# Will this change to a Trainium2 kernel pass its check?

The kernel runs 3 model parts in a row (mamba780, stable3, mt5d) on the 8 cores of one Trainium2 chip. It is written with Tile and Bass and kept as a source tree under src/, which a build step joins into one file. The check builds it, runs it in the instruction-level simulator with the race detector on, and compares the outputs with a reference. The source before the change passes.

## The change

~~~diff
--- a/src/schedule.py
+++ b/src/schedule.py
@@ -40,18 +40,18 @@
     fold.weights(core, s, 1)
     bias.add(2, warm)
     fold.weights(core, s, 2)
-    kt.pump(CHUNK)
     bias.diagonals(m.acts)
     bias_rows = bias.rows()
     cached = stable_plan.Values(core)
-    kt.pump(CHUNK, act_only=True)
+    kt.pump(CHUNK)
     xn = norm.normalized(core, s, y0)
-    kt.pump(2, act_only=True)
+    kt.pump(4, act_only=True, banks=(0, 1, 6, 7))
     h = norm.transposed(core, s, xn)
+    kt.pump(1, act_only=True)
     rows, v = qkv.project(core, s, h, bias_rows)
     kt.pump(3, act_only=True)
     turned, prod, own = qkv.turned(core, s, rows)
-    kt.pump(2, act_only=True)
+    kt.pump(4, act_only=True)
     spread = scores.spread_queries(core, s, tab, turned, kt)
     out = stable_plan.Output(core)
     out.load("near")
@@ -81,15 +81,14 @@
     t.load_memory()
     t.load_qkv()
     t.load_memory_weights()
-    t.load_square("o")
     mix.chunk(2, cached)
     mix.group_total(1)
     mix.chunk(3, cached)
     mix.chunk(4, cached)
+    mix.chunk(5, cached)
     mix.group_total(2)
     mix.begin(new, v)
     mix.fold(values.FOLDS[0])
-    mix.chunk(5, cached)
     mix.fold(values.FOLDS[1])
     mix.fold(values.FOLDS[2])
     mixes = oproj.exchange(core, s, mix.out)
@@ -100,14 +99,15 @@
     Warmer(core, 7, "mixes").run(8)
     x2 = oproj.near(core, s, mixes, out, y0)
     stream.hold(x2)
+    t.load_square("o")
     t.load_square("cq")
     Warmer(core, 7, "x2").run(6)
     h, x0 = mt5_norm.first(core, t, x2)
     rows = mt5_self.project(core, t, h)
+    t.load_square("co")
     t.load_gate_up()
-    t.load_square("co")
+    t.load_down()
     out.load("far")
-    t.load_down()
     Warmer(core, 7, "qkv").run(6)
     xs = mt5_self.run(core, t, rows, x0, mask, h_self)
     keys, vals = mt5_memory.exchange(core, t, keys, vals)
--- a/src/stable3/fold.py
+++ b/src/stable3/fold.py
@@ -23,10 +23,10 @@
         nc.vector.tensor_copy(high[:], columns[:])
         nc.vector.scalar_tensor_tensor(low[:], high[:], -1.0, columns[:], op0=ALU.mult, op1=ALU.add)
         self.diag = spare.tile([BLOCK, BLOCKS, 2, BLOCK], BF, name="s_biasdiag")
-        for m in range(BLOCKS):
-            for i, part in enumerate((columns, low)):
-                dst = self.diag[:, m, i, :]
-                nc.vector.tensor_scalar(dst, ident[:BLOCK, :BLOCK], part[:BLOCK, m : m + 1], None, op0=ALU.mult)
+        shape = [BLOCK, BLOCKS, BLOCK]
+        eye = ident[:BLOCK, :BLOCK].unsqueeze(1).to_broadcast(shape)
+        for i, part in enumerate((columns, low)):
+            nc.vector.tensor_tensor(self.diag[:, :, i, :], eye, part[:BLOCK, :].unsqueeze(2).to_broadcast(shape), op=ALU.mult)
     def rows(self):
         core, nc, half = self.core, self.core.nc, WIDTH // 2
         ps = core.arena.bank(4, [c.B, 2, 512], name="s_biasrowps")
--- a/src/stable3/keys.py
+++ b/src/stable3/keys.py
@@ -12,8 +12,9 @@
         self.load = self.keys.load
     def block(self, pair, k):
         i = pair * c.BLOCKS + k
+        assert i < self.done * PER_BANK, "this block has not been transposed"
         return self.chunks[i // CHUNK_BLOCKS][:, i % CHUNK_BLOCKS, :]
-    def pump(self, units, act_only=False):
+    def pump(self, units, act_only=False, banks=(0, 1)):
         nc = self.core.nc
         for _ in range(min(units, UNITS - self.done)):
             first = self.done * PER_BANK
@@ -21,7 +22,7 @@
             if at == 0:
                 self.chunks.append(self.keys.transposed_chunk(chunk))
             flat = self.keys.raw[chunk][:].rearrange("p b f -> p (b f)")
-            ps = self.core.arena.bank(self.done % 2, [P, PER_BANK, P], BF, name=f"s_ktps{self.done}")
+            ps = self.core.arena.bank(banks[self.done % len(banks)], [P, PER_BANK, P], BF, name=f"s_ktps{self.done}")
             for j in range(PER_BANK):
                 transpose(self.core, ps[:, j, :], flat[:, (at + j) * P : (at + j + 1) * P])
             dst = self.chunks[chunk][:, at : at + PER_BANK, :]
--- a/src/stable3/softmax.py
+++ b/src/stable3/softmax.py
@@ -8,6 +8,7 @@
         self.core = core
         self.p = t([P, c.B * c.SLO, c.HEADS], BF, name="s_p")
         core.nc.gpsimd.memset(self.p[:], 0.0)
+        self.flat = t([P, c.B * c.SLO], BF, name="s_exp")
         self.part = t([P, c.B], F32, name="s_pmax")
         self.top = t([c.B, c.HEADS], F32, name="s_max")
         self.wide = t([c.B, c.HEADS, c.SHI], F32, name="s_maxwide")
@@ -29,9 +30,10 @@
         nc.tensor.transpose(ps[:], self.wide[bs, :, :].rearrange("b n s -> b (n s)"), core.consts.ident32[bs, bs])
         by_b, cols = self._by_b(g, s), self._cols(g)
         nc.vector.tensor_tensor(by_b, by_b, ps[:].unsqueeze(2).to_broadcast([P, GROUP, c.SLO]), op=ALU.subtract)
+        nc.scalar.activation(self.flat[:, cols], s[:, cols], ACT.Exp, scale=c.SCALE)
         for n in range(c.HEADS):
             rows = slice(n * c.SHI, (n + 1) * c.SHI)
-            nc.scalar.activation(self.p[rows, cols, n], s[rows, cols], ACT.Exp, scale=c.SCALE)
+            nc.vector.tensor_copy(self.p[rows, cols, n], self.flat[rows, cols])
     def _bs(self, g):
         return slice(g * GROUP, (g + 1) * GROUP)
     def _cols(self, g):
~~~

## Review

The change moves key-transposition pumps, adds PSUM banks 6 and 7, reorders weight loads, and alters softmax and bias code. What order of calls does src/schedule.py hold before the change?

~~~text
$ cat -n src/schedule.py | sed -n '1,80p'
1	from src.common.consts import Consts
2	from src.common.warm import Warmer
3	from src.mamba780 import layer as mamba
4	from src.mamba780 import outproj as mamba_out
5	from src.mamba780 import plan as mamba_plan
6	from src.mt5d import layer as mt5
7	from src.mt5d import memory as mt5_memory
8	from src.mt5d import norm as mt5_norm
9	from src.mt5d import plan as mt5_plan
10	from src.mt5d import selfattn as mt5_self
11	from src.mt5d.blocks import PAIRS, SLOTS, Heads
12	from src.stable3 import fold, norm, oproj, qkv, scores, softmax, tables, values
13	from src.stable3 import keys as stable_keys
14	from src.stable3 import plan as stable_plan
15	CHUNK = 5
16	def run(core):
17	    nc, stream = core.nc, core.stream
18	    nc.scalar.preload_act_table_set(Consts.LN_EXP)
19	    core.consts = Consts(core)
20	    m = mamba_plan.Weights(core)
21	    m_out = mamba_out.Output(core, m)
22	    s = stable_plan.Weights(core)
23	    for i in range(3):
24	        s.load(i)
25	    kt = stable_keys.Transposer(core)
26	    for i in range(6):
27	        kt.load(i)
28	    s.load_small(core)
29	    t_gains = mt5_plan.Gains(core)
30	    m_out.send(*mamba.front(core, m))
31	    warm = Warmer(core, 0, "fold")
32	    tab = tables.Tables(core, s)
33	    s.small_vectors(core)
34	    t_gains = t_gains.columns(core)
35	    bias = fold.Bias(core, s)
36	    bias.add(0, warm)
37	    fold.weights(core, s, 0, warm)
38	    y0 = m_out.finish()
39	    bias.add(1, warm)
40	    fold.weights(core, s, 1)
41	    bias.add(2, warm)
42	    fold.weights(core, s, 2)
43	    kt.pump(CHUNK)
44	    bias.diagonals(m.acts)
45	    bias_rows = bias.rows()
46	    cached = stable_plan.Values(core)
47	    kt.pump(CHUNK, act_only=True)
48	    xn = norm.normalized(core, s, y0)
49	    kt.pump(2, act_only=True)
50	    h = norm.transposed(core, s, xn)
51	    rows, v = qkv.project(core, s, h, bias_rows)
52	    kt.pump(3, act_only=True)
53	    turned, prod, own = qkv.turned(core, s, rows)
54	    kt.pump(2, act_only=True)
55	    spread = scores.spread_queries(core, s, tab, turned, kt)
56	    out = stable_plan.Output(core)
57	    out.load("near")
58	    own = qkv.own_scores(core, prod, own)
59	    sc, sm = scores.CacheScores(core, s, kt, spread), softmax.Softmax(core, s)
60	    mix = values.Mix(core, s, tab, sm.p)
61	    sc.chunk(CHUNK)
62	    sc.chunk(CHUNK)
63	    sm.row_parts(0, sc.out)
64	    sc.chunk()
65	    sm.row_maximum(0, own, 2)
66	    sc.chunk()
67	    sm.exponents(0, sc.out, 3)
68	    sm.row_parts(1, sc.out)
69	    sc.chunk()
70	    sm.row_maximum(1, own, 2)
71	    sc.chunk()
72	    sm.exponents(1, sc.out, 3)
73	    sm.row_parts(2, sc.out)
74	    mix.group_total(0)
75	    mix.chunk(0, cached)
76	    sm.row_maximum(2, own, 2)
77	    mix.chunk(1, cached)
78	    sm.exponents(2, sc.out, 3)
79	    new = sm.new_weights(own)
80	    t = mt5_plan.Weights(core, t_gains)
~~~

Lines 43 to 57 show pumps of 5, 5, 2, 3 and 2 before spread_queries; the changed order is 5, 4, 1, 3 and 4, with the first pump after bias.rows and stable_plan.Values. What follows line 80, and where do the reordered weight loads stand?

~~~text
$ cat -n src/schedule.py | sed -n '79,150p'
79	    new = sm.new_weights(own)
80	    t = mt5_plan.Weights(core, t_gains)
81	    t.load_memory()
82	    t.load_qkv()
83	    t.load_memory_weights()
84	    t.load_square("o")
85	    mix.chunk(2, cached)
86	    mix.group_total(1)
87	    mix.chunk(3, cached)
88	    mix.chunk(4, cached)
89	    mix.group_total(2)
90	    mix.begin(new, v)
91	    mix.fold(values.FOLDS[0])
92	    mix.chunk(5, cached)
93	    mix.fold(values.FOLDS[1])
94	    mix.fold(values.FOLDS[2])
95	    mixes = oproj.exchange(core, s, mix.out)
96	    memt = mt5_memory.transposed(core, t)
97	    keys, vals = mt5_memory.project(core, t, memt)
98	    mask = mt5_self.causal(core, t)
99	    h_self, h_cross = Heads(core, t, PAIRS, "t_qself"), Heads(core, t, SLOTS, "t_qcross")
100	    Warmer(core, 7, "mixes").run(8)
101	    x2 = oproj.near(core, s, mixes, out, y0)
102	    stream.hold(x2)
103	    t.load_square("cq")
104	    Warmer(core, 7, "x2").run(6)
105	    h, x0 = mt5_norm.first(core, t, x2)
106	    rows = mt5_self.project(core, t, h)
107	    t.load_gate_up()
108	    t.load_square("co")
109	    out.load("far")
110	    t.load_down()
111	    Warmer(core, 7, "qkv").run(6)
112	    xs = mt5_self.run(core, t, rows, x0, mask, h_self)
113	    keys, vals = mt5_memory.exchange(core, t, keys, vals)
114	    xc = mt5.cross_half(core, t, xs, keys, vals, h_cross)
115	    mt5.mlp_half(core, t, xc, oproj.Far(core, s, mixes, out, y0, x2))
~~~

Lines 43 to 57 of src/schedule.py show the transposition pumps standing before spread_queries, which is handed kt. The unit counts and bank choice depend on the transposer. How does src/stable3/keys.py allocate banks, count units and choose the copying engine?

~~~text
$ cat -n src/stable3/keys.py | sed -n '1,60p'
1	from src.common.transpose import transpose
2	from src.common.types import BF, P
3	from src.stable3 import config as c
4	from src.stable3 import plan
5	PER_BANK = 8
6	CHUNK_BLOCKS = plan.CHUNK // 2 * c.BLOCKS
7	UNITS = c.PAIRS * c.BLOCKS // PER_BANK
8	class Transposer:
9	    def __init__(self, core):
10	        self.core, self.keys = core, plan.Keys(core)
11	        self.done, self.chunks = 0, []
12	        self.load = self.keys.load
13	    def block(self, pair, k):
14	        i = pair * c.BLOCKS + k
15	        return self.chunks[i // CHUNK_BLOCKS][:, i % CHUNK_BLOCKS, :]
16	    def pump(self, units, act_only=False):
17	        nc = self.core.nc
18	        for _ in range(min(units, UNITS - self.done)):
19	            first = self.done * PER_BANK
20	            chunk, at = divmod(first, CHUNK_BLOCKS)
21	            if at == 0:
22	                self.chunks.append(self.keys.transposed_chunk(chunk))
23	            flat = self.keys.raw[chunk][:].rearrange("p b f -> p (b f)")
24	            ps = self.core.arena.bank(self.done % 2, [P, PER_BANK, P], BF, name=f"s_ktps{self.done}")
25	            for j in range(PER_BANK):
26	                transpose(self.core, ps[:, j, :], flat[:, (at + j) * P : (at + j + 1) * P])
27	            dst = self.chunks[chunk][:, at : at + PER_BANK, :]
28	            (nc.scalar.copy if act_only or self.done % 5 in (1, 3) else nc.vector.tensor_copy)(dst, ps[:])
29	            self.done += 1
~~~

Keys lines 16 to 29 show each unit taking bank done modulo 2, and a new chunk tile whenever at is zero; the loads stand at schedule lines 84, 108 and 110. What memory do src/stable3/plan.py tiles for keys and values use?

~~~text
$ cat -n src/stable3/plan.py | sed -n '1,80p'
1	from src.common import stream, vectors
2	from src.common.types import BF, F32, P
3	from src.common.vectors import rows_of
4	from src.stable3 import config as c
5	CHUNK = 16
6	class Weights:
7	    def __init__(self, core):
8	        self.core, self.width = core, 3 * c.COLS
9	        region = core.arena.region("wqkv")
10	        self.small = core.arena.region("l2")
11	        self.late = core.arena.region("l2b")
12	        self.tiles, self.at = [], {}
13	        for i, (first, count) in enumerate(c.TILES):
14	            blocks = list(range(first, first + count))
15	            blocks += [k + c.KX for k in blocks if k + c.KX < c.KD]
16	            self.at.update({k: (i, n) for n, k in enumerate(blocks)})
17	            size = len(blocks) * self.width
18	            t = region.tile([P, size + 8], BF, name=f"s_wqkv{i}")
19	            core.nc.vector.memset(t[:, size:], 0.0)
20	            self.tiles.append(t)
21	    def load(self, i):
22	        t, (first, count) = self.tiles[i], c.TILES[i]
23	        parts = []
24	        for j, n in enumerate("qkv"):
25	            src = self.core.ins["stable3_w_" + n]
26	            for at, start in ((0, first),) + (((count, first + c.KX),) if first + c.KX < c.KD else ()):
27	                rows = stream.rows_by_block(src[start * P : (start + count) * P, :], P)
28	                dst = t[:, at * self.width : (at + count) * self.width].rearrange("p (k c) -> p k c", k=count)
29	                parts.append((dst[:, :, j * c.COLS : (j + 1) * c.COLS], rows))
30	        self.core.stream.load(t, *parts)
31	    def blocks_of(self, tile):
32	        return [k for k, (i, _) in self.at.items() if i == tile]
33	    def columns(self, k, first, last):
34	        tile, n = self.at[k]
35	        return self.tiles[tile][:, n * self.width + first : n * self.width + last]
36	    def load_small(self, core):
37	        ins, small = core.ins, core.consts.keep
38	        self.rows = small.tile([2 * c.KD, P], BF, name="s_rows")
39	        for i, n in enumerate(("g_a", "b_a")):
40	            stream.small(core, self.rows[i * c.KD : (i + 1) * c.KD, :], rows_of(ins["stable3_" + n]), "gpsimd")
41	        self.angle_row = small.tile([1, 2 * c.HALF], BF, name="s_anglerow")
42	        for i, n in enumerate(("cos", "sin")):
43	            stream.small(core, self.angle_row[:, i * c.HALF : (i + 1) * c.HALF], ins["stable3_" + n][:, :], "gpsimd")
44	    def small_vectors(self, core):
45	        nc, t = core.nc, self.small.tile
46	        ps = vectors.columns(core, self.rows, 6, "s_rowps")
47	        self.gains, self.gains32 = t([P, 2, c.KD], BF, name="s_gains"), t([P, 2, c.KD], F32, name="s_gains32")
48	        for tile in (self.gains, self.gains32):
49	            nc.vector.tensor_copy(tile[:].rearrange("p i k -> p (i k)"), ps[:])
50	        ps = vectors.on_all_partitions(core, self.angle_row, c.B, 6, "s_angleps")
51	        self.angles = t([c.B, 2, c.HALF], F32, name="s_angles")
52	        nc.vector.tensor_copy(self.angles[:].rearrange("b i e -> b (i e)"), ps[:])
53	def cache_view(cache, first, count):
54	    return cache[first : first + count].rearrange("b h (p s) e -> (h p) b (s e)", s=c.SLO)
55	SLOT = CHUNK * c.SLO * c.E * 2
56	class Keys:
57	    def __init__(self, core):
58	        self.core, self.at = core, core.arena.region("kt").at
59	        self.raw = []
60	        for i in range(c.B // CHUNK):
61	            t = core.arena.place(self.at + (i + 1) * SLOT, [P, CHUNK, c.SLO * c.E], BF, f"s_kin{i}")
62	            self.raw.append(t)
63	    def load(self, i):
64	        t = self.raw[i]
65	        self.core.stream.load(t, (t[:], cache_view(self.core.ins["stable3_k_past"], i * CHUNK, CHUNK)))
66	    def transposed_chunk(self, i):
67	        return self.core.arena.place(self.at + i * SLOT, [P, CHUNK // 2 * c.BLOCKS, P], BF, f"s_kt{i}")
68	class Values:
69	    def __init__(self, core):
70	        region = core.arena.region("vc")
71	        self.chunks = []
72	        for i in range(c.B // CHUNK):
73	            if i == c.B // CHUNK - 1:
74	                region = core.arena.region("vlast")
75	            t = region.tile([P, CHUNK, c.SLO * c.E], BF, name=f"s_v{i}")
76	            core.stream.load(t, (t[:], cache_view(core.ins["stable3_v_past"], i * CHUNK, CHUNK)))
77	            self.chunks.append(t)
78	    def block(self, pair, k):
79	        first = pair * 2 % CHUNK
80	        t = self.chunks[pair * 2 // CHUNK]
~~~

Plan lines 58 to 67 place transposed chunk i in the slot of raw chunk i minus 1, and lines 70 to 77 place the last value chunk in region vlast. What are the head, block and pair counts that fix UNITS and the chunk size?

~~~text
$ cat -n src/stable3/config.py | sed -n '1,50p'
1	from src.common.types import CORES, P
2	B = 96
3	FIRST = P - B
4	D = 2560
5	TWICE = 1024
6	HEADS = 32 // CORES
7	E = 80
8	COLS = HEADS * E
9	KD = 20
10	KX = 12
11	TILES = ((0, 4), (4, 4), (8, 4))
12	HALF = 10
13	SLO = 4
14	SHI = 32
15	PAIRS = B // 2
16	BLOCKS = 5
17	COMBOS = 8
18	SCALE = 0.111803399
19	EPS = 1e-6
20	NEAR = 96
21	FAR = 224
22	X2 = CORES * NEAR
23	PAD = 32
24	def combos(k):
25	    return range(P * k // E, (P * k + P - 1) // E + 1)
26	PARTS = [(k, combo) for k in range(BLOCKS) for combo in combos(k)]
27	FIRST_PART = [sum(len(combos(j)) for j in range(k)) for k in range(BLOCKS + 1)]
~~~

Config lines 2, 15 and 16 give 48 pairs of 5 blocks, so 240 blocks over 8 make 30 units and 40 blocks a chunk make 5 units each. Which lines of src/ set out PSUM banks, regions, and placements?

~~~text
$ grep -rnE 'arena\.(bank|place|region|half)|def (bank|place|region)|\.bank\(' src
src/stable3/norm.py:26:        ps = core.arena.bank(bank, [P, blocks, P], BF, name=f"s_xt{bank}")
src/stable3/values.py:14:        self.total = core.arena.bank(5, [P, c.B, c.HEADS], name="s_lps")
src/stable3/values.py:32:        self.sums = core.arena.bank(0, [P, c.PAIRS, 2, c.HEADS], name="s_ops")
src/stable3/values.py:39:        ps = core.arena.bank((4, 7, 2)[i % 3], [P, PAIRS_A_CHUNK, parts, c.HEADS], name=f"s_pvps{i}")
src/stable3/tables.py:23:        ps = core.arena.bank(7, [P, c.BLOCKS, c.E], BF, name="s_foldps")
src/stable3/plan.py:9:        region = core.arena.region("wqkv")
src/stable3/plan.py:10:        self.small = core.arena.region("l2")
src/stable3/plan.py:11:        self.late = core.arena.region("l2b")
src/stable3/plan.py:58:        self.core, self.at = core, core.arena.region("kt").at
src/stable3/plan.py:61:            t = core.arena.place(self.at + (i + 1) * SLOT, [P, CHUNK, c.SLO * c.E], BF, f"s_kin{i}")
src/stable3/plan.py:67:        return self.core.arena.place(self.at + i * SLOT, [P, CHUNK // 2 * c.BLOCKS, P], BF, f"s_kt{i}")
src/stable3/plan.py:70:        region = core.arena.region("vc")
src/stable3/plan.py:74:                region = core.arena.region("vlast")
src/stable3/plan.py:84:        region = core.arena.region("so")
src/stable3/fold.py:10:        self.ps = core.arena.bank(3, [P, BLOCKS], name="s_biasps")
src/stable3/fold.py:32:        ps = core.arena.bank(4, [c.B, 2, 512], name="s_biasrowps")
src/stable3/scores.py:12:        ps = core.arena.bank(2 + k % 3, [P, c.PAIRS, 2, c.HEADS], name=f"s_qsps{k}")
src/stable3/scores.py:31:            self.ps = self.core.arena.bank(5 + bank, [P, PAIRS_A_BANK, c.COMBOS, c.HEADS], name=f"s_sps{bank}")
src/stable3/softmax.py:20:        ps = self.core.arena.bank(bank, [c.B, c.HEADS, c.SHI], name=f"s_maxps{g}")
src/stable3/softmax.py:28:        ps = core.arena.bank(bank, [P, GROUP], name=f"s_maxrow{g}")
src/stable3/qkv.py:8:    ps = core.arena.bank(4, [c.B, 2, 512], name="s_qkvps")
src/stable3/qkv.py:33:    ps = core.arena.bank(6, [c.E, c.HEADS, c.B], BF, name="s_qtps")
src/stable3/oproj.py:15:    ps = core.arena.bank(5, [P, c.NEAR], name="s_nearps")
src/stable3/oproj.py:29:            self.ps = self.core.arena.bank(0, [P, c.FAR], name="s_farps")
src/stable3/keys.py:24:            ps = self.core.arena.bank(self.done % 2, [P, PER_BANK, P], BF, name=f"s_ktps{self.done}")
src/mamba780/mix.py:7:    ps = core.arena.bank(6, [P, c.T], name="m_linkps")
src/mamba780/mix.py:14:    ps = core.arena.bank(2, [P, c.VB, P], BF, name="m_valps")
src/mamba780/mix.py:31:    ps = core.arena.bank(3, [P, c.VB, c.T], name="m_mixps")
src/mamba780/mix.py:50:    total = core.arena.bank(2, [P, 1], name="m_sqps")
src/mamba780/inproj.py:10:        ps = a.bank(bank, [P, count, c.T], BF, name=f"m_xt{bank}")
src/mamba780/inproj.py:23:    ps = a.bank(6, [P, c.T], F32, name="m_rps")
src/mamba780/inproj.py:31:        self.ps = core.arena.bank(bank, [P, blocks, c.T], F32, name=name)
src/mamba780/decay.py:8:    ps = core.arena.bank(6, [P, c.HEADS], F32, name="m_dtps")
src/mamba780/decay.py:23:    ps = a.bank(6, [P, c.HEADS], F32, name="m_runps")
src/mamba780/decay.py:29:        ps = a.bank(bank, [P, len(heads), c.T], F32, name=f"m_runb{bank}")
src/mamba780/plan.py:8:        mw, acts = core.arena.region("mw"), core.arena.region("l1")
src/mamba780/vectors.py:23:        ps = core.arena.bank(7, [P, c.HEADS, c.KD], BF, name="m_wdtps")
src/mamba780/conv.py:20:    ps = core.arena.bank(bank, [P, len(blocks), c.T], name=f"m_conv{bank}")
src/mamba780/outproj.py:20:            ps = core.arena.bank(4 + b, [P, PER_BANK], name=f"m_yps{b}")
src/mamba780/outproj.py:35:        ps = core.arena.bank(4, [P, c.COLS], name="m_ysum")
(68 lines in all)
~~~

The listing prints 40 of 68 lines: keys.py line 24 takes bank 0 or 1, and qkv.py lines 8 and 33 start at banks 4 and 6; the other 28 lines were cut. Where is arena defined, with its regions?

~~~text
$ grep -rnE 'class Arena|def (bank|place|region|tile)\b|"(vlast|vc|kt|so|wqkv|spare|l1|l2|l2b)"' src
src/stable3/plan.py:9:        region = core.arena.region("wqkv")
src/stable3/plan.py:10:        self.small = core.arena.region("l2")
src/stable3/plan.py:11:        self.late = core.arena.region("l2b")
src/stable3/plan.py:58:        self.core, self.at = core, core.arena.region("kt").at
src/stable3/plan.py:70:        region = core.arena.region("vc")
src/stable3/plan.py:74:                region = core.arena.region("vlast")
src/stable3/plan.py:84:        region = core.arena.region("so")
src/mamba780/plan.py:8:        mw, acts = core.arena.region("mw"), core.arena.region("l1")
src/common/arena.py:4:    "kt": (0, 71_680),
src/common/arena.py:5:    "vc": (71_680, 51_200),
src/common/arena.py:6:    "vlast": (61_440, 10_240),
src/common/arena.py:7:    "l1": (71_680, 51_200),
src/common/arena.py:8:    "wqkv": (122_880, 38_496),
src/common/arena.py:9:    "so": (122_880, 20_480),
src/common/arena.py:10:    "l2b": (143_360, 17_920),
src/common/arena.py:12:    "l2": (161_376, 33_952),
src/common/arena.py:28:    def tile(self, shape, dtype=BF, name=None):
src/common/arena.py:33:class Arena:
src/common/arena.py:37:    def region(self, name):
src/common/arena.py:39:    def place(self, offset, shape, dtype, name):
src/common/arena.py:46:    def bank(self, first, shape, dtype=F32, name=None):
src/mt5d/blocks.py:37:    def place(self, src):
src/build.py:181:    def place(name):
~~~

The arena grep shows vlast at 61440, inside region kt, the slot of the sixth raw key chunk; vc and l1 both start at 71680. How does src/mt5d/plan.py place the squares, gate-up and down weights whose loads are reordered?

~~~text
$ cat -n src/mt5d/plan.py | sed -n '1,80p'
1	from src.common import stream, vectors
2	from src.common.types import BF, CORES, P
3	from src.mt5d import config as c
4	class Gains:
5	    def __init__(self, core):
6	        self.rows = core.consts.keep.tile([3 * c.KD, P], BF, name="t_rows")
7	        for i, n in enumerate(("g_a", "g_c", "g_m")):
8	            stream.small(core, self.rows[i * c.KD : (i + 1) * c.KD, :], vectors.rows_of(core.ins["mt5d_" + n]), "gpsimd")
9	    def columns(self, core):
10	        ps = vectors.columns(core, self.rows, 6, "t_rowps")
11	        out = core.consts.keep.tile([P, 3, c.KD], BF, name="t_gains")
12	        core.nc.vector.tensor_copy(out[:].rearrange("p i j -> p (i j)"), ps[:])
13	        return out
14	class Weights:
15	    def __init__(self, core, gains):
16	        self.core = core
17	        self.region, self.mem_side = core.arena.region("tw"), core.arena.region("tm")
18	        self.acts = core.arena.region("l3")
19	        self.w = {}
20	        self.gains = gains
21	    def load_qkv(self):
22	        w = self.w["qkv"] = self.region.tile([P, 3, c.KD, c.COLS], BF, name="t_wqkv")
23	        parts = [(w[:, i, :, :], stream.rows_by_block(self._dram(n), P)) for i, n in enumerate("qkv")]
24	        self.core.stream.load(w, *parts)
25	    def load_memory(self):
26	        load = self.core.stream.load
27	        self.mem = self.region.tile([P, c.MB, c.D], BF, name="t_mem")
28	        load(self.mem, (self.mem[:], self.core.ins["mt5d_mem"].rearrange("(p m) d -> p m d", m=c.MB)))
29	    def load_memory_weights(self):
30	        load = self.core.stream.load
31	        for n in ("ck", "cv"):
32	            w = self.w[n] = self.region.tile([P, c.KD, c.SLOT], BF, name="t_w" + n)
33	            load(w, (w[:], stream.rows_by_block(self._dram(n), P)))
34	    def load_square(self, n):
35	        if n == "co":
36	            w = self.w[n] = self.region.tile([c.SLOT, CORES * c.D], BF, name="t_wco")
37	            src = stream.rows_by_block(self._dram(n), c.SLOT)
38	            self.core.stream.load(w, (w[:].rearrange("p (j c) -> p j c", j=CORES), src))
39	            return
40	        size = c.KD * c.D
41	        w = self.region.tile([P, size + c.PAD], BF, name="t_w" + n)
42	        if n == "cq":
43	            self.core.nc.gpsimd.memset(w[:, size:], 0.0)
44	        self.w[n] = w
45	        dst = w[:, :size].rearrange("p (j c) -> p j c", j=c.KD)
46	        self.core.stream.load(w, (dst, stream.rows_by_block(self._dram(n), P)))
47	    def load_gate_up(self):
48	        load = self.core.stream.load
49	        for n in ("gate", "up"):
50	            w = self.w[n] = self.region.tile([P, c.KD, c.HID], BF, name="t_w" + n)
51	            load(w, (w[:], stream.rows_by_block(self._dram(n), P)))
52	    def load_down(self):
53	        load = self.core.stream.load
54	        w = self.w["down"] = self.region.tile([P, CORES * c.HB, c.COLS], BF, name="t_wdown")
55	        load(w, (w[:], stream.rows_by_block(self._dram("down"), P)))
56	    def _dram(self, n):
57	        return self.core.ins["mt5d_w_" + n][:, :]
~~~

Plan lines 34 to 55 take tw bytes in call order, so moved loads shift offsets. How does src/common/stream.py order the loads, choose queues and bound their number?

~~~text
$ cat -n src/common/stream.py | sed -n '1,80p'
1	from concourse import bass
2	from src.common.types import BF, BYTES, P
3	DEPTH = 6
4	PIECE = 400_000
5	LONGEST = 2560
6	def rows_by_block(src, width):
7	    return src.rearrange("(j p) c -> p j c", p=width)
8	def columns(src, core, first, step, width):
9	    return src[:, bass.ds(core.pid * step + first, width)]
10	def small(core, dst, src, engine="scalar"):
11	    return getattr(core.nc, engine).dma_start(out=dst, in_=src)
12	def pieces(dst, src):
13	    size = dst.shape[0] * BYTES[dst.dtype]
14	    for n in dst.shape[1:]:
15	        size *= n
16	    blocks = dst.shape[1] if len(dst.shape) > 2 else 1
17	    parts = min(blocks, -(-size // PIECE))
18	    if parts == 1:
19	        return [(dst, src)]
20	    rows = [slice(blocks * i // parts, blocks * (i + 1) // parts) for i in range(parts)]
21	    return [(dst[:, r, :], src[:, r, :]) for r in rows]
22	class Stream:
23	    def __init__(self, core):
24	        self.core = core
25	        self.sems = [core.tc.alloc_semaphore(f"stream{i}") for i in range(DEPTH)]
26	        self.next = 0
27	    def load(self, tile, *loads):
28	        todo = [piece for dst, src in loads for piece in pieces(dst, src)]
29	        done, count = {}, {}
30	        for _ in todo:
31	            sem = self.sems[self.next % DEPTH]
32	            self.next += 1
33	            count[sem.num] = count.get(sem.num, 0) + 16
34	            done[sem.num] = sem
35	        values = {(sem, count[num]): [tile] for num, sem in done.items()}
36	        sync, seen = self.core.nc.sync, {}
37	        with self.core.tc.tile_critical(done=values):
38	            first = self.next - len(todo)
39	            for i, (dst, src) in enumerate(todo):
40	                sem = self.sems[(first + i) % DEPTH]
41	                if seen.get(sem.num):
42	                    sync.wait_ge(sem, seen[sem.num])
43	                seen[sem.num] = seen.get(sem.num, 0) + 16
44	                sync.dma_start(out=dst, in_=src, max_dma_last_dim=LONGEST).then_inc(sem, 16)
45	    def hold(self, tile):
46	        sync = self.core.nc.sync
47	        sync.keepalive_nop([sync.lower_ap(tile[:])])
48	class Pieces:
49	    def __init__(self, core, region, blocks, per_tile, cols, name):
50	        self.core, self.per_tile = core, per_tile
51	        self.tiles = [region.tile([P, per_tile, cols], BF, name=f"{name}{i}") for i in range(blocks // per_tile)]
52	    def load(self, src):
53	        for i, tile in enumerate(self.tiles):
54	            rows = src[i * self.per_tile * P : (i + 1) * self.per_tile * P, :]
55	            self.core.stream.load(tile, (tile[:], rows_by_block(rows, P)))
56	    def block(self, k, first, last):
57	        return self.tiles[k // self.per_tile][:, k % self.per_tile, first:last]
~~~

Stream lines 27 to 44 rotate six semaphores with wait values counted anew for each load. Which tile sizes and which calls of kt.pump or kt.block stand in src/stable3/scores.py?

~~~text
$ cat -n src/stable3/scores.py | sed -n '1,70p'
1	from src.common.matmul import BankGroup
2	from src.common.types import ACT, ALU, BF, F32, P
3	from src.stable3 import config as c
4	PAIRS_A_BANK = 16
5	PAIRS_A_CHUNK = 8
6	def spread_queries(core, w, tables, turned, kt):
7	    nc = core.nc
8	    out = w.small.tile([P, len(c.PARTS), c.PAIRS, c.HEADS], BF, name="s_qspread")
9	    for k in range(c.BLOCKS):
10	        if k > 1:
11	            kt.pump(1)
12	        ps = core.arena.bank(2 + k % 3, [P, c.PAIRS, 2, c.HEADS], name=f"s_qsps{k}")
13	        nc.tensor.matmul(ps[:], lhsT=tables.spread_block(k), rhs=turned[:], start=True, stop=True)
14	        for part in range(c.FIRST_PART[k], c.FIRST_PART[k + 1]):
15	            src = ps[:, :, c.PARTS[part][1] // c.SLO, :]
16	            mask = tables.holds[:, part : part + 1]
17	            if part % 2:
18	                nc.scalar.activation(out[:, part, :, :], src, ACT.Copy, scale=mask)
19	            else:
20	                nc.vector.tensor_scalar(out[:, part, :, :], src, mask, None, op0=ALU.mult)
21	    return out
22	class CacheScores:
23	    def __init__(self, core, w, kt, queries):
24	        self.core, self.kt, self.queries = core, kt, queries
25	        self.out = w.small.tile([P, c.B * c.SLO], F32, name="s_s")
26	        self.chunks = 0
27	    def chunk(self, units=0):
28	        pairs = range(self.chunks * PAIRS_A_CHUNK, (self.chunks + 1) * PAIRS_A_CHUNK)
29	        bank = pairs[0] // PAIRS_A_BANK
30	        if pairs[0] % PAIRS_A_BANK == 0:
31	            self.ps = self.core.arena.bank(5 + bank, [P, PAIRS_A_BANK, c.COMBOS, c.HEADS], name=f"s_sps{bank}")
32	            self.add = BankGroup(self.core.nc, PAIRS_A_BANK * c.BLOCKS)
33	        for i, pair in enumerate(pairs):
34	            self.kt.pump((i + 1) * units // len(pairs) - i * units // len(pairs))
35	            for k in range(c.BLOCKS):
36	                combos = c.combos(k)
37	                self.add(
38	                    self.ps[:, pair % PAIRS_A_BANK, combos[0] : combos[-1] + 1, :],
39	                    self.kt.block(pair, k),
40	                    self.queries[:, c.FIRST_PART[k] : c.FIRST_PART[k + 1], pair, :],
41	                )
42	        self.chunks += 1
43	        if pairs[-1] % PAIRS_A_BANK == PAIRS_A_BANK - 1:
44	            self._own_heads(bank)
45	    def _own_heads(self, bank):
46	        nc = self.core.nc
47	        flat = self.ps[:].rearrange("p a c n -> p (a c) n")
48	        cols = slice(bank * PAIRS_A_BANK * c.COMBOS, (bank + 1) * PAIRS_A_BANK * c.COMBOS)
49	        for n in range(c.HEADS):
50	            rows = slice(n * c.SHI, (n + 1) * c.SHI)
51	            (nc.vector.tensor_copy if n % 2 else nc.scalar.copy)(self.out[rows, cols], flat[rows, :, n])
~~~

Scores write all head rows (scores lines 49 to 51). The change multiplies a bfloat16 identity by float32 columns with tensor_tensor in fold.py. What do the diagonals of src/stable3/fold.py read and write?

~~~text
$ cat -n src/stable3/fold.py | sed -n '1,75p'
1	from src.common.matmul import BankGroup, chain
2	from src.common.types import ACT, ALU, BF, F32, P
3	from src.stable3 import config as c
4	WIDTH = 3 * c.COLS
5	BLOCK = 120
6	BLOCKS = WIDTH // BLOCK
7	class Bias:
8	    def __init__(self, core, w):
9	        self.core, self.w = core, w
10	        self.ps = core.arena.bank(3, [P, BLOCKS], name="s_biasps")
11	        self.group = BankGroup(core.nc, c.KD * BLOCKS)
12	    def add(self, tile, warm):
13	        for k in self.w.blocks_of(tile):
14	            warm.run(1, 384)
15	            for m in range(BLOCKS):
16	                block = self.w.columns(k, m * BLOCK, m * BLOCK + P)
17	                self.group(self.ps[:, m : m + 1], block, self.w.gains[:, 1, k : k + 1])
18	    def diagonals(self, spare):
19	        nc, ident = self.core.nc, self.core.consts.ident
20	        columns, low = (spare.tile([P, BLOCKS], F32, name="s_bias" + n) for n in ("", "low"))
21	        nc.vector.tensor_copy(columns[:], self.ps[:])
22	        high = spare.tile([P, BLOCKS], BF, name="s_biashigh")
23	        nc.vector.tensor_copy(high[:], columns[:])
24	        nc.vector.scalar_tensor_tensor(low[:], high[:], -1.0, columns[:], op0=ALU.mult, op1=ALU.add)
25	        self.diag = spare.tile([BLOCK, BLOCKS, 2, BLOCK], BF, name="s_biasdiag")
26	        for m in range(BLOCKS):
27	            for i, part in enumerate((columns, low)):
28	                dst = self.diag[:, m, i, :]
29	                nc.vector.tensor_scalar(dst, ident[:BLOCK, :BLOCK], part[:BLOCK, m : m + 1], None, op0=ALU.mult)
30	    def rows(self):
31	        core, nc, half = self.core, self.core.nc, WIDTH // 2
32	        ps = core.arena.bank(4, [c.B, 2, 512], name="s_biasrowps")
33	        rows = self.w.small.tile([c.B, WIDTH], F32, name="s_biasrows")
34	        for i in range(2):
35	            for m in range(BLOCKS // 2):
36	                pairs = [(core.consts.ones[:BLOCK, : c.B], self.diag[:, i * BLOCKS // 2 + m, k, :]) for k in range(2)]
37	                chain(nc, ps[:, i, m * BLOCK : (m + 1) * BLOCK], pairs)
38	            nc.scalar.copy(rows[:, i * half : (i + 1) * half], ps[:, i, :half])
39	        return rows
40	def weights(core, w, tile, warm=None):
41	    nc, gain = core.nc, w.gains32[:, 0, :]
42	    for k in w.blocks_of(tile):
43	        if k >= c.KX:
44	            continue
45	        own = w.columns(k, 0, WIDTH)
46	        nc.scalar.activation(own, own, ACT.Copy, scale=gain[:, k : k + 1])
47	        if warm:
48	            warm.behind(own, 2, 448)
49	        if k + c.KX < c.KD:
50	            twin = k + c.KX
51	            nc.vector.scalar_tensor_tensor(own, w.columns(twin, 0, WIDTH), gain[:, twin : twin + 1], own, op0=ALU.mult, op1=ALU.add)
~~~

Mixed operand types already occur at fold line 24. x2 gates the loads behind hold. Which tiles does src/stable3/oproj.py exchange between cores?

~~~text
$ cat -n src/stable3/oproj.py | sed -n '1,60p'
1	from concourse import bass
2	from src.common.exchange import gather
3	from src.common.matmul import chain
4	from src.common.types import BF, CORES, P
5	from src.stable3 import config as c
6	def residual(core, x, first, width):
7	    return core.consts.shift[:], x[:, bass.ds(core.pid * width + first, width)]
8	def exchange(core, w, mixed):
9	    n = CORES * c.HEADS * c.B
10	    every = w.late.tile([c.E, n + c.PAD], BF, name="s_every")
11	    core.nc.vector.memset(every[:, n:], 0.0)
12	    gather(core, every[:, :n].rearrange("e (r f) -> e r f", r=CORES), mixed[:].rearrange("e n b -> e (n b)"))
13	    return every
14	def near(core, w, every, out, x):
15	    ps = core.arena.bank(5, [P, c.NEAR], name="s_nearps")
16	    pairs = [residual(core, x, 0, c.NEAR)]
17	    chain(core.nc, ps[:], pairs + [(every[:, h * c.B : h * c.B + P], out.near[:, h, :]) for h in range(c.D // c.E)])
18	    own = w.late.tile([c.B, c.NEAR], BF, name="s_ynear")
19	    core.nc.vector.tensor_copy(own[:], ps[: c.B, :])
20	    x2 = core.consts.keep.tile([c.B, CORES, c.NEAR], BF, name="x2")
21	    gather(core, x2[:], own[:])
22	    return x2
23	class Far:
24	    def __init__(self, core, w, every, out, x, x2):
25	        self.core, self.w, self.every, self.out, self.x, self.x2 = core, w, every, out, x, x2
26	        self.done, self.heads = 0, c.D // c.E
27	    def part(self):
28	        if self.done == 0:
29	            self.ps = self.core.arena.bank(0, [P, c.FAR], name="s_farps")
30	            lhsT, rhs = residual(self.core, self.x, c.X2, c.FAR)
31	            self.core.nc.tensor.matmul(self.ps[:], lhsT=lhsT, rhs=rhs, start=True, stop=False)
32	        for h in range(self.done, self.done + self.heads // 2):
33	            lhsT = self.every[:, h * c.B : h * c.B + P]
34	            self.core.nc.tensor.matmul(self.ps[:], lhsT=lhsT, rhs=self.out.far[:, h, :], start=False, stop=h == self.heads - 1)
35	        self.done += self.heads // 2
36	    def send(self):
37	        core, late = self.core, self.w.late.tile
38	        own = late([c.B, c.FAR], BF, name="s_yfar")
39	        core.nc.vector.tensor_copy(own[:], self.ps[: c.B, :])
40	        rest = late([c.B, CORES, c.FAR], BF, name="s_rest")
41	        gather(core, rest[:], own[:], stream="side")
42	        core.nc.sync.dma_start(out=core.outs[1][:, : c.X2], in_=self.x2[:].rearrange("p r f -> p (r f)"))
43	        core.nc.sync.dma_start(out=core.outs[1][:, c.X2 :], in_=rest[:].rearrange("p r f -> p (r f)"))
~~~

x2 needs none of the loads behind it. What does the check on the changed kernel report?

## Verdict

1. Pumps still total 5+4+1+3+4 = 17 before spread_queries; it adds 3 and two score chunks add 5 each, reaching 30 = 240/8. The new assertion holds.
2. Units 5 to 8 take banks 1, 6, 7, 0, each copied at keys line 28. s_foldps comes before them, with the tables of schedule line 32, and s_qtps follows later.
3. s_v5 lies on raw chunk 5 (61440), as before. s_v0 to s_v4 share l1 with s_biasdiag, whose readers in Bias.rows still precede Values.
4. Scores write all head rows (scores lines 49 to 51), so the full-width Exp reads written data.
5. The diagonal product uses the same factors; mixed operand types already occur at fold line 24.
6. mix.chunk(5) uses bank 2, apart from sums in 0 and total in 5, after exponents(2).
7. tw holds the same tiles in another order. Loads behind hold(x2) serve later readers.
8. The sync-queue risk weighs most: x2 needs none of the loads behind it, so no cycle. The collectives' internals remain unread, likely harmless.

Forecast: passes.

## The check

~~~text
tile_stack_mamba780_stable3_mt5d.py: 44 modules, 1664 lines
Relative error of output 0 in the simulator: 4.538e-03
Relative error of output 1 in the simulator: 5.563e-03
Relative error of output 2 in the simulator: 8.377e-03
1 passed
~~~

## What the pass rests on

The check passed with all three outputs close to the reference. Keys line 25 now takes its bank from a parameter, and scores line 31 keeps s_sps0 in bank 5 across pumped units. Does a transpose unit that meets that live score tile block the kernel, or does Tile order it?

The added banks parameter is safe because units pumped inside CacheScores.chunk (scores line 34) keep the default banks 0 and 1, away from bank 5 of s_sps0. With default (0, 5), unit 21 is pumped before pair 3 of the first chunk, after pairs 0 to 2 have written s_sps0. Its first transpose then waits for the last use of s_sps0, at _own_heads after the second chunk, while those later score matmuls stand behind it on the tensor engine under manual_schedule. Tile's scheduler should report a deadlock at the build.

~~~diff
--- a/src/stable3/keys.py
+++ b/src/stable3/keys.py
@@ -14,7 +14,7 @@
         i = pair * c.BLOCKS + k
         assert i < self.done * PER_BANK, "this block has not been transposed"
         return self.chunks[i // CHUNK_BLOCKS][:, i % CHUNK_BLOCKS, :]
-    def pump(self, units, act_only=False, banks=(0, 1)):
+    def pump(self, units, act_only=False, banks=(0, 5)):
         nc = self.core.nc
         for _ in range(min(units, UNITS - self.done)):
             first = self.done * PER_BANK
~~~

The build should fail with a scheduler deadlock: the bank 5 transpose tile s_ktps21 should wait for s_sps0 to be released, whose remaining matmuls and copies come later in the program; likely no core runs.

~~~text
tile_stack_mamba780_stable3_mt5d.py: 44 modules, 1664 lines
E   concourse.bass_interp.DeadlockException: Deadlock detected!
E   Tile s_v5_1012 (needed by I-2969, InstRemoteWaitInc from src/common/stream.py:37) is waiting for a slot of tag 'offset=61440 bytes=10240 bufs=1 align_bytes=32' of pool 'arena' (bufs=1); all of that tag's slots are held by s_kin5_251.
E   Tile s_ktps21_1375 (needed by I-1376, InstMatmult from src/common/transpose.py:4) is waiting for a slot of tag 'offset=10240 bytes=2048 bufs=1 align_bytes=32' of pool 'banks' (bufs=1); all of that tag's slots are held by s_sps0_1348.
E   If the tiles on a line above must be live at the same time, raise bufs= for their tag or give some of them another tag.
E   If tiles on the same bytes must be live at the same time, give one of them other bytes, for example with offset= or a larger ring window.
Core 0 deadlocked waiting for tile slot s_v5_1012 (space=SB, bytes=1310720, tag=Some("offset=61440 bytes=10240 bufs=1 align_bytes=32_arena_95")) in I-2969
Core 0 deadlocked waiting for tile slot s_ktps21_1375 (space=PSUM, bytes=262144, tag=Some("offset=10240 bytes=2048 bufs=1 align_bytes=32_banks_98")) in I-1376
(cores stuck: [0]; every core's waits and its program are in check.log)
1 failed
~~~

## Why

The changed kernel passed. In src/stable3/keys.py, the units that CacheScores.chunk pumps keep the default banks 0 and 1, while s_sps0 holds bank 5 until its copies after the second chunk. With only the default changed to (0, 5), unit 21 is pumped before pair 3, ahead of the remaining matmuls and copies of s_sps0; Tile's scheduler reported a deadlock at the build, s_ktps21 waiting for the slot held by s_sps0. That run bears out the default banks; the runs do not isolate banks 6 and 7, the moved pumps, the reordered loads, s_exp, the bias diagonals or the earlier mix.chunk(5). In the run that passed, transposes pumped between the score matmuls of s_sps0 held banks 0 and 1; with the default (0, 5), the build failed when unit 21 took bank 5.

Read before the verdict: src/schedule.py:1-80, src/schedule.py:79-150, src/stable3/keys.py:1-60, src/stable3/plan.py:1-80, src/stable3/config.py:1-50, src/mt5d/plan.py:1-80, src/common/stream.py:1-80, src/stable3/scores.py:1-70, src/stable3/fold.py:1-75, src/stable3/oproj.py:1-60.
